# Will this change to a Trainium2 kernel pass its check?

The kernel runs 3 model parts in a row (gte, moonl, ernie) on the 8 cores of one Trainium2 chip. It is written with Tile and Bass and kept as a source tree under src/, which a build step joins into one file. The check builds it, runs it in the instruction-level simulator with the race detector on, and compares the outputs with a reference. The source before the change passes.

## The change

~~~diff
--- a/src/common/stream.py
+++ b/src/common/stream.py
@@ -1,16 +1,9 @@
 RING = 8
-IN_FLIGHT = 4
-PIECE = 512
-def first(nc, ring, loads):
+def issue(nc, ring, loads):
     for i, (_, dst, src) in enumerate(loads):
         if i >= RING:
             nc.sync.wait_ge(*there(ring, i - RING))
         nc.sync.dma_start(out=dst, in_=src).then_inc(ring[i % RING], 16)
-def issue(nc, ring, loads):
-    for i, (_, dst, src) in enumerate(loads):
-        if i >= IN_FLIGHT:
-            nc.sync.wait_ge(*there(ring, i - IN_FLIGHT))
-        nc.sync.dma_start(out=dst, in_=src, max_dma_last_dim=PIECE).then_inc(ring[i % RING], 16)
 def there(ring, i):
     return ring[i % RING], 16 * (i // RING + 1)
 def list_done(done, ring, loads):
@@ -18,7 +11,6 @@
         done.setdefault(there(ring, i), []).append(t[:])
 def by_rows(w):
     return w.rearrange("(c p) n -> p c n", p=128)
-def chunks(t, w):
-    rows = w.shape[0]
-    return [(t, t[0 : min(128, rows - r), r // 128, :], w[r : min(r + 128, rows), :]) for r in range(0, rows, 128)]
+def whole_weight(t, w):
+    return t, t[:], by_rows(w[:])
 
--- a/src/ernie/load.py
+++ b/src/ernie/load.py
@@ -4,16 +4,15 @@
 OP = mybir.AluOpType
 def angle_loads(p, ins):
     return [(p.cs, p.cs[i : i + 1, :], ins["ernie_" + n][:]) for i, n in enumerate(("cos", "sin"))]
-def cache_loads(t, cache):
-    halves = (slice(0, 6), slice(6, 11))
-    return [(t(u)[0], t(u)[1][:, j, :], cache[u, 0].rearrange("(p j) e -> p j e", p=128)[:, j, :]) for u in range(6) for j in halves]
+def of_sequence(cache, u):
+    return cache[u, 0].rearrange("(p j) e -> p j e", p=128)
 def key_loads(p, ins):
-    return cache_loads(lambda u: (p.k[u], p.k[u]), ins["ernie_k_past"])
+    return [(p.k[u], p.k[u][:], of_sequence(ins["ernie_k_past"], u)) for u in range(6)]
 def value_loads(p, ins):
-    return cache_loads(lambda u: (p.v, p.v[:, u]), ins["ernie_v_past"])
+    return [(p.v, p.v[:, u], of_sequence(ins["ernie_v_past"], u)) for u in range(6)]
 def weight_loads(p, ins, names):
     by_name = dict(q=p.wq, k=p.wk, v=p.wv, o=p.wo, gate=p.gate, up=p.up, down=p.down)
-    return [x for n in names for x in stream.chunks(by_name[n], ins["ernie_w_" + n])]
+    return [stream.whole_weight(by_name[n], ins["ernie_w_" + n]) for n in names]
 def build_turn(tc, nc, c, p, a, s):
     bank, done = a.bank_bf(7), {}
     with tc.tile_critical(name="ernie_turn", done=done):
--- a/src/gte/ffn.py
+++ b/src/gte/ffn.py
@@ -3,7 +3,7 @@
 from src.common.order import whole
 OP, ACT = mybir.AluOpType, mybir.ActivationFunctionType
 def loads(p, ins):
-    return [x for w, n in ((p.gate, "gate"), (p.up, "up"), (p.down, "down")) for x in stream.chunks(w, ins["gte_w_" + n])]
+    return [stream.whole_weight(w, ins["gte_w_" + n]) for w, n in ((p.gate, "gate"), (p.up, "up"), (p.down, "down"))]
 def gate_up(nc, p, a, s, f, piece):
     x = p.x1_all[piece][:].rearrange("p r (k i) -> p r k i", k=3)
     for i, w in enumerate((p.gate, p.up)):
--- a/src/gte/mix.py
+++ b/src/gte/mix.py
@@ -5,7 +5,7 @@
 ACT = mybir.ActivationFunctionType
 def loads(p, ins):
     by_group = ins["gte_w_o"][:].rearrange("(g f) n -> f g n", g=4)
-    return [(w, w[:, g, :], by_group[rows, g, :]) for w, rows in ((p.wo_a, slice(0, 128)), (p.wo_b, slice(128, 192))) for g in range(4)]
+    return [(p.wo_a, p.wo_a[:], by_group[0:128]), (p.wo_b, p.wo_b[:], by_group[128:192])]
 def scratch(p):
     return SimpleNamespace(zb=p.zb, c=p.c, sq=p.sq, r=p.r, n=p.n)
 def projection(nc, c, p, a, s, z):
--- a/src/gte/project.py
+++ b/src/gte/project.py
@@ -57,7 +57,6 @@
 def run(tc, nc, c, p, a, s, pid, loads):
     done = {}
     with tc.tile_critical(name="gte_project", done=done):
-        nc.sync.wait_ge(s.pe[0], 1)
         stream.issue(nc, s.load, loads)
         stream.list_done(done, s.load, loads)
         pack(nc, p, s)
--- a/src/gte/rows.py
+++ b/src/gte/rows.py
@@ -60,7 +60,7 @@
 def run(tc, nc, c, p, a, s, ins, pid):
     todo, done = loads(p, ins), {}
     with tc.tile_critical(name="gte_rows", done=done):
-        stream.first(nc, s.load, todo)
+        stream.issue(nc, s.load, todo)
         nc.gpsimd.memset(c.ones[:], 1.0).then_inc(s.pool[0], 1)
         nc.gpsimd.wait_ge(s.pool[0], 1)
         pick_diagonal = dict(pattern=[[-1, 128]], base=0, channel_multiplier=1)
--- a/src/moonl/load.py
+++ b/src/moonl/load.py
@@ -5,11 +5,15 @@
 OP = mybir.AluOpType
 def loads(p, ins):
     angles = [(p.cs, p.cs[:, i], ins["moonl_" + n][:].rearrange("(t p) e -> p t e", p=128)) for i, n in enumerate(("cos", "sin"))]
-    return angles + [x for w, n in ((p.wkv, "kv"), (p.wq, "q"), (p.lift, "lift")) for x in stream.chunks(w, ins["moonl_w_" + n])]
+    return angles + [stream.whole_weight(w, ins["moonl_w_" + n]) for w, n in ((p.wkv, "kv"), (p.wq, "q"), (p.lift, "lift"))]
 def ffn_loads(p, ins):
-    return [x for w, n in ((p.gate, "gate"), (p.up, "up"), (p.down, "down")) for x in stream.chunks(w, ins["moonl_w_" + n])]
+    down = ins["moonl_w_down"]
+    return [
+        stream.whole_weight(p.gate, ins["moonl_w_gate"]), stream.whole_weight(p.up, ins["moonl_w_up"]),
+        (p.down, p.down[:, 0:5, :], stream.by_rows(down[0:640, :])), (p.down, p.down[0:64, 5, :], down[640:704, :]),
+    ]
 def mix_loads(p, ins):
-    return stream.chunks(p.wo, ins["moonl_w_o"])
+    return [stream.whole_weight(p.wo, ins["moonl_w_o"])]
 def fold(nc, gain, p, s, w, n, out, count):
     parts = [t[:, :, 0:n] for t in p.scaled]
     for k in range(8):
--- a/src/schedule.py
+++ b/src/schedule.py
@@ -35,46 +35,47 @@
     gte_rows.run(tc, nc, c, g, a, s, ins, pid)
     consts.masks(tc, nc, c, s)
     gte_project.run(tc, nc, c, g, a, s, pid, gte_mix.loads(g, ins) + moonl_load.loads(m, ins) + consts.loads(c, ins))
-    gte_attend.run(tc, nc, c, g, a, s, gte_ffn.loads(g, ins) + ernie_load.angle_loads(e, ins))
+    wide, keys = moonl_load.ffn_loads(m, ins), ernie_load.key_loads(e, ins)
+    gte_attend.run(tc, nc, c, g, a, s, gte_ffn.loads(g, ins) + ernie_load.angle_loads(e, ins) + wide[0:1])
     for i in range(2):
         exchange.scatter(cc, i, g.mix[i][:], g.mix_send[i][:])
     moonl_load.spread_angles(tc, nc, m, s)
     consts.vector_columns(tc, nc, c, a, s)
     moonl_load.turn_angles(tc, nc, c, m, a, s)
-    wide = moonl_load.ffn_loads(m, ins)
-    gte_mix.run(tc, nc, c, g, a, s, pid, wide[0:8])
+    gte_mix.run(tc, nc, c, g, a, s, pid, wide[1:2])
     for q in range(2):
         exchange.scatter(cc, 2 + q, g.x1_all[q][:], g.x1_send[q][:])
     moonl_load.pack(tc, nc, c, m, s)
     ernie_load.build_turn(tc, nc, c, e, a, s)
-    gte_ffn.run(tc, nc, c, g, a, s, moonl_load.mix_loads(m, ins) + wide[8:16])
+    gte_ffn.run(tc, nc, c, g, a, s, moonl_load.mix_loads(m, ins) + keys[0:3])
     for q in range(3):
         exchange.scatter(cc, 4 + q, g.y_all[q][:], g.y_send[q][:])
-    gte_finish.run(tc, nc, c, g, a, s, wide[16:22])
+    gte_finish.run(tc, nc, c, g, a, s, wide[2:4])
     moonl_enter.run(tc, nc, c, m, a, s, g.y0, pid)
     for q in range(2):
         exchange.gather(cc, 7 + q, m.h_all[q][:], m.h[q][:].rearrange("p k i -> p (k i)"))
     exchange.gather(cc, 9, m.lk_all[:], m.lk[:].rearrange("p k i -> p (k i)"))
     gte_finish.rows(tc, nc, c, g, a, s)
     moonl_project.pads(tc, nc, m, s)
-    moonl_project.run(tc, nc, c, m, a, s, ernie_load.key_loads(e, ins) + ernie_load.weight_loads(e, ins, ("k", "v", "gate")))
+    ernie_load.turn_keys(tc, nc, c, e, a, s, (0,))
+    moonl_project.run(tc, nc, c, m, a, s, keys[3:6] + ernie_load.weight_loads(e, ins, ("k", "v", "gate", "q")))
     exchange.credit(cc, 22)
     exchange.to_first(tc, cc, 10, g.y0_all[:], g.y0_rows[:])
     moonl_attend.run(tc, nc, c, m, a, s, [])
     exchange.scatter(cc, 11, m.mix[:], m.mix_send[:])
-    ernie_load.turn_keys(tc, nc, c, e, a, s, (0, 1, 2))
+    ernie_load.turn_keys(tc, nc, c, e, a, s, (1, 2, 3))
     moonl_mix.run(tc, nc, c, m, a, s, g.y0)
     gte_finish.store(nc, g, outs[0])
     for q in range(2):
         exchange.scatter(cc, 12 + q, m.h2_all[q][:], m.h2_send[q][:])
-    ernie_load.turn_keys(tc, nc, c, e, a, s, (3, 4, 5))
-    moonl_ffn.run(tc, nc, m, a, s, ernie_load.weight_loads(e, ins, "q") + ernie_load.value_loads(e, ins))
+    ernie_load.turn_keys(tc, nc, c, e, a, s, (4, 5))
+    moonl_ffn.run(tc, nc, m, a, s, ernie_load.weight_loads(e, ins, "o") + ernie_load.value_loads(e, ins))
     for q in range(4):
         exchange.scatter(cc, 14 + q, m.y_all[q][:], m.y_send[q][:])
     moonl_finish.run(tc, nc, c, m, a, s, e.x_send)
     exchange.scatter(cc, 18, e.x_all[:], e.x_send[:])
     moonl_finish.rows(tc, nc, c, m, a, s)
-    ernie_enter.run(tc, nc, c, e, a, s, ernie_load.weight_loads(e, ins, ("o", "up", "down")))
+    ernie_enter.run(tc, nc, c, e, a, s, ernie_load.weight_loads(e, ins, ("up", "down")))
     exchange.credit(cc, 23)
     exchange.to_first(tc, cc, 19, m.y1_all[:], m.y1_rows[:])
     ernie_attend.run(tc, nc, c, e, a, s)
~~~

## Review

The change raises the in-flight limit of issue from four loads to eight, drops the row pieces from the load stream and reorders loads across stages in src/schedule.py. The first question is what the stage order of src/schedule.py is before the change.

~~~text
$ cat -n src/schedule.py | sed -n '1,80p'
1	from src.common import consts, exchange, sems
2	from src.common.arena import Arena
3	from src.ernie import attend as ernie_attend
4	from src.ernie import enter as ernie_enter
5	from src.ernie import ffn as ernie_ffn
6	from src.ernie import finish as ernie_finish
7	from src.ernie import load as ernie_load
8	from src.ernie import mix as ernie_mix
9	from src.ernie import plan as ernie_plan
10	from src.gte import attend as gte_attend
11	from src.gte import ffn as gte_ffn
12	from src.gte import finish as gte_finish
13	from src.gte import mix as gte_mix
14	from src.gte import plan as gte_plan
15	from src.gte import project as gte_project
16	from src.gte import rows as gte_rows
17	from src.moonl import attend as moonl_attend
18	from src.moonl import enter as moonl_enter
19	from src.moonl import ffn as moonl_ffn
20	from src.moonl import finish as moonl_finish
21	from src.moonl import load as moonl_load
22	from src.moonl import mix as moonl_mix
23	from src.moonl import plan as moonl_plan
24	from src.moonl import project as moonl_project
25	def run(tc, ins, outs):
26	    nc = tc.nc
27	    a, s = Arena(nc), sems.alloc(tc)
28	    c, g, m, e = consts.place(a), gte_plan.place(a), moonl_plan.place(a), ernie_plan.place(a)
29	    landing = [t[:] for t in (*g.mix, *g.x1_all, *g.y_all, g.y0_all, *m.h_all, m.lk_all, m.mix, *m.h2_all, *m.y_all, m.y1_all, e.x_all, e.z_all, e.y_all)]
30	    with tc.manual_schedule(), exchange.opened(tc, landing, 24) as cc:
31	        program(tc, nc, ins, outs, cc, a, s, c, g, m, e)
32	def program(tc, nc, ins, outs, cc, a, s, c, g, m, e):
33	    pid = nc.vector.partition_id()
34	    nc.scalar.preload_act_table_set("natural_log_exp_and_others")
35	    gte_rows.run(tc, nc, c, g, a, s, ins, pid)
36	    consts.masks(tc, nc, c, s)
37	    gte_project.run(tc, nc, c, g, a, s, pid, gte_mix.loads(g, ins) + moonl_load.loads(m, ins) + consts.loads(c, ins))
38	    gte_attend.run(tc, nc, c, g, a, s, gte_ffn.loads(g, ins) + ernie_load.angle_loads(e, ins))
39	    for i in range(2):
40	        exchange.scatter(cc, i, g.mix[i][:], g.mix_send[i][:])
41	    moonl_load.spread_angles(tc, nc, m, s)
42	    consts.vector_columns(tc, nc, c, a, s)
43	    moonl_load.turn_angles(tc, nc, c, m, a, s)
44	    wide = moonl_load.ffn_loads(m, ins)
45	    gte_mix.run(tc, nc, c, g, a, s, pid, wide[0:8])
46	    for q in range(2):
47	        exchange.scatter(cc, 2 + q, g.x1_all[q][:], g.x1_send[q][:])
48	    moonl_load.pack(tc, nc, c, m, s)
49	    ernie_load.build_turn(tc, nc, c, e, a, s)
50	    gte_ffn.run(tc, nc, c, g, a, s, moonl_load.mix_loads(m, ins) + wide[8:16])
51	    for q in range(3):
52	        exchange.scatter(cc, 4 + q, g.y_all[q][:], g.y_send[q][:])
53	    gte_finish.run(tc, nc, c, g, a, s, wide[16:22])
54	    moonl_enter.run(tc, nc, c, m, a, s, g.y0, pid)
55	    for q in range(2):
56	        exchange.gather(cc, 7 + q, m.h_all[q][:], m.h[q][:].rearrange("p k i -> p (k i)"))
57	    exchange.gather(cc, 9, m.lk_all[:], m.lk[:].rearrange("p k i -> p (k i)"))
58	    gte_finish.rows(tc, nc, c, g, a, s)
59	    moonl_project.pads(tc, nc, m, s)
60	    moonl_project.run(tc, nc, c, m, a, s, ernie_load.key_loads(e, ins) + ernie_load.weight_loads(e, ins, ("k", "v", "gate")))
61	    exchange.credit(cc, 22)
62	    exchange.to_first(tc, cc, 10, g.y0_all[:], g.y0_rows[:])
63	    moonl_attend.run(tc, nc, c, m, a, s, [])
64	    exchange.scatter(cc, 11, m.mix[:], m.mix_send[:])
65	    ernie_load.turn_keys(tc, nc, c, e, a, s, (0, 1, 2))
66	    moonl_mix.run(tc, nc, c, m, a, s, g.y0)
67	    gte_finish.store(nc, g, outs[0])
68	    for q in range(2):
69	        exchange.scatter(cc, 12 + q, m.h2_all[q][:], m.h2_send[q][:])
70	    ernie_load.turn_keys(tc, nc, c, e, a, s, (3, 4, 5))
71	    moonl_ffn.run(tc, nc, m, a, s, ernie_load.weight_loads(e, ins, "q") + ernie_load.value_loads(e, ins))
72	    for q in range(4):
73	        exchange.scatter(cc, 14 + q, m.y_all[q][:], m.y_send[q][:])
74	    moonl_finish.run(tc, nc, c, m, a, s, e.x_send)
75	    exchange.scatter(cc, 18, e.x_all[:], e.x_send[:])
76	    moonl_finish.rows(tc, nc, c, m, a, s)
77	    ernie_enter.run(tc, nc, c, e, a, s, ernie_load.weight_loads(e, ins, ("o", "up", "down")))
78	    exchange.credit(cc, 23)
79	    exchange.to_first(tc, cc, 19, m.y1_all[:], m.y1_rows[:])
80	    ernie_attend.run(tc, nc, c, e, a, s)
~~~

The stage order is printed: moonl gate moves from src/schedule.py line 45 to the stage of line 38, keys 0 to 2 move ahead of line 60, and turn_keys of sequence 0 moves before it. The ordering of loads moved earlier depends on where their destination tiles lie. The question here is what address each gte tile of src/gte/plan.py occupies.

~~~text
$ cat -n src/gte/plan.py | sed -n '1,80p'
1	from types import SimpleNamespace
2	from src.common.arena import BF, F32
3	def place(a):
4	    p = SimpleNamespace()
5	    p.wq = a.at("w0", 0, "gte_wq", [128, 6, 384])
6	    p.wk = a.at("w0", 4608, "gte_wk", [128, 6, 384])
7	    p.wv = a.at("w0", 9216, "gte_wv", [128, 6, 192])
8	    p.wo_a = a.at("w0", 11520, "gte_wo_a", [128, 4, 768])
9	    p.wo_b = a.at("w0", 17664, "gte_wo_b", [64, 4, 768])
10	    p.gate = a.at("w0", 23808, "gte_gate", [128, 6, 768])
11	    p.up = a.at("w0", 33024, "gte_up", [128, 6, 768])
12	    p.down = a.at("w0", 42240, "gte_down", [128, 6, 768])
13	    p.rows = a.at("kv", 0, "gte_rows", [128, 5, 768])
14	    p.cs = a.at("kv", 7680, "gte_cs", [128, 2, 5, 32])
15	    p.cs4 = a.at("kv", 8320, "gte_cs4", [128, 2, 5, 128])
16	    p.xt = a.at("kv", 10880, "gte_xt", [128, 6, 640])
17	    p.xq = a.at("kv", 18560, "gte_xq", [128, 6, 320])
18	    p.cst = a.at("kv", 22400, "gte_cst", [128, 2, 640])
19	    p.csq = a.at("kv", 24960, "gte_csq", [128, 2, 320])
20	    p.kt = [a.at("kv", 26240 + 1280 * i, f"gte_kt{i}", [128, 640]) for i in range(2)]
21	    p.va = a.at("kv", 28800, "gte_va", [128, 5, 3, 128])
22	    p.brow = a.at("kv", 32640, "gte_brow", [1, 2, 384])
23	    p.bv = a.at("kv", 34176, "gte_bv", [1, 192])
24	    p.bcol = a.at("kv", 34560, "gte_bcol", [128, 6], F32)
25	    p.xown = a.at("kv", 34592, "gte_xown", [128, 6, 80])
26	    p.pt = [a.at("act", 3200 * i, f"gte_pt{i}", [128, 5, 320]) for i in range(3)]
27	    p.rec = [a.at("act", 9600 + 1280 * h, f"gte_rec{h}", [64, 320], F32) for h in range(3)]
28	    p.diag = [a.at("act", 13440 + 640 * i, f"gte_diag{i}", [128, 320]) for i in range(3)]
29	    p.negm = a.at("act", 15360, "gte_negm", [128, 16], F32)
30	    p.qz = [a.at("act", 15424 + 640 * h, f"gte_qz{h}", [128, 320]) for h in range(3)]
31	    p.mix_send = [a.at("act", 17344, "gte_mix_send0", [128, 8, 40]), a.at("act", 17984, "gte_mix_send1", [64, 8, 40])]
32	    p.t = [a.at("act", 18624 + 1280 * i, f"gte_t{i}", [128, 320], F32) for i in range(4)]
33	    p.mix = [a.at("rx", 17408, "gte_mix0", [128, 8, 40]), a.at("rx", 18048, "gte_mix1", [64, 8, 40])]
34	    p.zb = a.at("act", 23744, "gte_zb", [128, 6, 80])
35	    p.c = a.at("act", 24704, "gte_c", [128, 6, 80], F32)
36	    p.sq = a.at("act", 26624, "gte_sq", [128, 6, 80])
37	    p.r = a.at("act", 27584, "gte_r", [128, 80], F32)
38	    p.n = a.at("act", 27904, "gte_n", [128, 6, 80], F32)
39	    p.x1 = a.at("act", 29824, "gte_x1", [128, 6, 80])
40	    p.x1_send = [a.at("act", 30784 + 1920 * q, f"gte_x1_send{q}", [128, 8, 120]) for q in range(2)]
41	    p.y0 = a.at("act", 34624, "gte_y0", [128, 6, 80])
42	    p.y0_all = a.at("w0", 43008, "gte_y0_all", [80, 8, 768])
43	    p.y0_rows = a.at("act", 35584, "gte_y0_rows", [80, 768])
44	    p.x1_all = [a.at("rx", 1920 * q, f"gte_x1_all{q}", [128, 8, 120]) for q in range(2)]
45	    p.act = [a.at("act", 1280 * i, f"gte_act{i}", [128, 320], F32) for i in range(2)]
46	    p.hid = a.at("act", 2560, "gte_hid", [128, 6, 320])
47	    p.y_send = [a.at("act", 6400 + 1280 * q, f"gte_y_send{q}", [128, 8, 80]) for q in range(3)]
48	    p.y_all = [a.at("rx", 4096 + 1280 * q, f"gte_y_all{q}", [128, 8, 80]) for q in range(3)]
49	    return p
~~~

The moonl gate, up and down loads move or change shape in the change. The question here is at what addresses src/moonl/plan.py places these weights and which other moonl tiles share those bytes.

~~~text
$ cat -n src/moonl/plan.py | sed -n '1,80p'
1	from types import SimpleNamespace
2	from src.common.arena import BF, F32
3	def place(a):
4	    p = SimpleNamespace()
5	    p.wq = a.at("w1", 0, "moonl_wq", [128, 8, 192])
6	    p.wq4 = a.at("w1", 3072, "moonl_wq4", [128, 6, 256])
7	    p.wkv = a.at("w1", 6144, "moonl_wkv", [128, 8, 288])
8	    p.wkv4 = a.at("w1", 10752, "moonl_wkv4", [128, 6, 320])
9	    p.lift = a.at("w1", 14592, "moonl_lift", [128, 2, 256])
10	    p.lift4 = a.at("w1", 15616, "moonl_lift4", [128, 2, 256])
11	    p.gate = a.at("w1", 16640, "moonl_gate", [128, 8, 704])
12	    p.up = a.at("w1", 27904, "moonl_up", [128, 8, 704])
13	    p.down = a.at("w1", 39168, "moonl_down", [128, 6, 1024])
14	    p.wo = a.at("w0", 0, "moonl_wo", [128, 8, 1024])
15	    p.scaled = [a.at("act", 18624 + 2304 * i, f"moonl_scaled{i}", [128, 2, 288], F32) for i in range(2)]
16	    p.cs = a.at("act", 37120, "moonl_cs", [128, 2, 4, 16])
17	    p.cs8 = a.at("act", 37376, "moonl_cs8", [128, 2, 4, 128])
18	    p.cos = a.at("act", 39424, "moonl_cos", [128, 512])
19	    p.sin = a.at("act", 40448, "moonl_sin", [128, 512])
20	    p.lk = a.at("act", 41472, "moonl_lk", [128, 3, 64])
21	    p.sq = a.at("act", 23744, "moonl_sq", [128, 8, 64])
22	    p.r = a.at("act", 24768, "moonl_r", [128, 64], F32)
23	    p.h = [a.at("act", 25024 + 384 * q, f"moonl_h{q}", [128, 3, 64]) for q in range(2)]
24	    p.lg = a.at("act", 25792, "moonl_lg", [128, 2, 64], F32)
25	    p.kt_own = [a.at("act", 26304 + 256 * i, f"moonl_kt_own{i}", [32, 64], F32) for i in range(2)]
26	    p.h_all = [a.at("rx", 8192 + 3072 * q, f"moonl_h_all{q}", [128, 8, 192]) for q in range(2)]
27	    p.lk_all = a.at("rx", 14336, "moonl_lk_all", [128, 8, 192])
28	    p.qt = [a.at("act", 1024 * h, f"moonl_qt{h}", [128, 512]) for h in range(2)]
29	    p.kt = [a.at("act", 2048 + 1024 * h, f"moonl_kt{h}", [128, 512]) for h in range(2)]
30	    p.t = [a.at("act", 4096 + 2048 * i, f"moonl_t{i}", [64, 512], F32) for i in range(2)]
31	    p.va = a.at("act", 8192, "moonl_va", [128, 4, 2, 128])
32	    p.pt = [a.at("act", 10240 + 2560 * h, f"moonl_pt{h}", [128, 1280]) for h in range(2)]
33	    p.diag = [a.at("act", 15360 + 1024 * h, f"moonl_diag{h}", [128, 512]) for h in range(2)]
34	    p.negm = a.at("act", 17408, "moonl_negm", [128, 8], F32)
35	    p.rec = [a.at("act", 17472 + 2048 * h, f"moonl_rec{h}", [64, 2, 256], F32) for h in range(2)]
36	    p.mix_send = a.at("act", 41856, "moonl_mix_send", [128, 8, 64])
37	    p.mix = a.at("rx", 17408, "moonl_mix", [128, 8, 64])
38	    p.z = a.at("act", 4096, "moonl_z", [128, 8, 64], F32)
39	    p.zg = a.at("act", 6144, "moonl_zg", [128, 8, 64], F32)
40	    p.h2 = a.at("act", 8192, "moonl_h2", [128, 8, 64])
41	    p.h2_send = [a.at("act", 26816 + 2048 * q, f"moonl_h2_send{q}", [128, 8, 128]) for q in range(2)]
42	    p.h2_all = [a.at("rx", 2048 * q, f"moonl_h2_all{q}", [128, 8, 128]) for q in range(2)]
43	    p.act = [a.at("act", 17472 + 1024 * i, f"moonl_act{i}", [128, 256], F32) for i in range(2)]
44	    p.hid = a.at("act", 19520, "moonl_hid", [128, 6, 256])
45	    p.y_send = [a.at("act", 10240 + 1024 * q, f"moonl_y_send{q}", [128, 8, 64]) for q in range(4)]
46	    p.y_all = [a.at("rx", 4096 + 1024 * q, f"moonl_y_all{q}", [128, 8, 64]) for q in range(4)]
47	    p.y1 = a.at("act", 22592, "moonl_y1", [128, 8, 64])
48	    p.y1_all = a.at("w1", 16640, "moonl_y1_all", [64, 8, 1024])
49	    p.y1_rows = a.at("act", 0, "moonl_y1_rows", [64, 1024])
50	    return p
~~~

Ernie keys 0 to 2 and the q and o weights move to earlier stages in the change. The question here is at what addresses src/ernie/plan.py places k, wq, wo, v and the other weights.

~~~text
$ cat -n src/ernie/plan.py | sed -n '1,80p'
1	from types import SimpleNamespace
2	from src.common.arena import BF, F32
3	def place(a):
4	    p = SimpleNamespace()
5	    p.wq = a.at("w0", 16384, "ernie_wq", [128, 8, 1024])
6	    p.wk = a.at("w0", 32768, "ernie_wk", [128, 8, 128])
7	    p.wv = a.at("w0", 34816, "ernie_wv", [128, 8, 128])
8	    p.wo = a.at("w1", 0, "ernie_wo", [128, 8, 1024])
9	    p.gate = a.at("w0", 36864, "ernie_gate", [128, 8, 384])
10	    p.up = a.at("w0", 43008, "ernie_up", [128, 8, 384])
11	    p.down = a.at("w0", 49152, "ernie_down", [128, 3, 1024])
12	    p.v = a.at("kv", 0, "ernie_v", [128, 6, 11, 128])
13	    p.kt = a.at("kv", 16896, "ernie_kt", [128, 6, 1408])
14	    p.k = [a.at("kv", 2816 * u, f"ernie_k{u}", [128, 11, 128]) for u in range(6)]
15	    p.x_send = a.at("act", 28416, "ernie_x_send", [128, 8, 48])
16	    p.x_all = a.at("rx", 8192, "ernie_x_all", [128, 8, 48])
17	    p.sq = a.at("act", 29184, "ernie_sq", [128, 8, 24])
18	    p.r = a.at("act", 29568, "ernie_r", [128, 24], F32)
19	    p.xg = a.at("act", 29664, "ernie_xg", [128, 8, 6], F32)
20	    p.h = a.at("act", 29856, "ernie_h", [128, 8, 6])
21	    p.qk = a.at("act", 29952, "ernie_qk", [128, 54])
22	    p.qkr = a.at("act", 30080, "ernie_qkr", [128, 54])
23	    p.vn = a.at("act", 30208, "ernie_vn", [128, 6], F32)
24	    p.top = a.at("act", 30240, "ernie_top", [128, 48])
25	    p.top2 = a.at("act", 30336, "ernie_top2", [128, 48])
26	    p.negm = a.at("act", 30432, "ernie_negm", [48, 1], F32)
27	    p.diag = a.at("act", 30464, "ernie_diag", [48, 48])
28	    p.pt = a.at("act", 30560, "ernie_pt", [128, 6, 11, 8])
29	    p.pn, p.tot, p.rec, p.o, p.o2 = (a.at("act", 31616 + 192 * i, f"ernie_{n}", [128, 48], F32) for i, n in enumerate(("pn", "tot", "rec", "o", "o2")))
30	    p.mix = a.at("act", 32576, "ernie_mix", [128, 48])
31	    p.z_part = a.at("act", 32672, "ernie_z_part", [128, 48], F32)
32	    p.z_all = a.at("rx", 8960, "ernie_z_all", [128, 8, 48], F32)
33	    p.z = a.at("act", 32864, "ernie_z", [128, 8, 24], F32)
34	    p.zg = a.at("act", 33632, "ernie_zg", [128, 8, 24], F32)
35	    p.h2 = a.at("act", 34400, "ernie_h2", [128, 8, 24])
36	    p.act = a.at("act", 34784, "ernie_act", [128, 72], F32)
37	    p.hid = a.at("act", 35072, "ernie_hid", [128, 3, 24])
38	    p.y_part = a.at("act", 35232, "ernie_y_part", [128, 192])
39	    p.y_all = a.at("rx", 10496, "ernie_y_all", [128, 8, 192])
40	    p.y2 = a.at("act", 35616, "ernie_y2", [128, 8, 24])
41	    p.y2_rows = a.at("act", 36096, "ernie_y2_rows", [24, 1024])
42	    p.cs = a.at("const", 2720, "ernie_cs", [2, 64])
43	    p.cs2 = a.at("const", 2848, "ernie_cs2", [2, 128])
44	    p.cols = a.at("const", 3104, "ernie_cols", [128, 2], F32)
45	    p.turn_a = a.at("const", 3136, "ernie_turn_a", [128, 128])
46	    return p
~~~

The plans show ernie k at kv 0 to 16896 over gte rows, cs, cs4 and xt; ernie kt from kv 16896 over gte xq, cst and kt; ernie wo at w1 0 over moonl wq to lift4. The key and value loads and turn_keys are in src/ernie/load.py, which the change edits. The question here is what turn_keys waits on, which semaphores, banks and tiles it uses, and whether its count depends on the call order.

~~~text
$ cat -n src/ernie/load.py | sed -n '1,70p'
1	from concourse import mybir
2	from src.common import stream
3	from src.common.order import whole
4	OP = mybir.AluOpType
5	def angle_loads(p, ins):
6	    return [(p.cs, p.cs[i : i + 1, :], ins["ernie_" + n][:]) for i, n in enumerate(("cos", "sin"))]
7	def cache_loads(t, cache):
8	    halves = (slice(0, 6), slice(6, 11))
9	    return [(t(u)[0], t(u)[1][:, j, :], cache[u, 0].rearrange("(p j) e -> p j e", p=128)[:, j, :]) for u in range(6) for j in halves]
10	def key_loads(p, ins):
11	    return cache_loads(lambda u: (p.k[u], p.k[u]), ins["ernie_k_past"])
12	def value_loads(p, ins):
13	    return cache_loads(lambda u: (p.v, p.v[:, u]), ins["ernie_v_past"])
14	def weight_loads(p, ins, names):
15	    by_name = dict(q=p.wq, k=p.wk, v=p.wv, o=p.wo, gate=p.gate, up=p.up, down=p.down)
16	    return [x for n in names for x in stream.chunks(by_name[n], ins["ernie_w_" + n])]
17	def build_turn(tc, nc, c, p, a, s):
18	    bank, done = a.bank_bf(7), {}
19	    with tc.tile_critical(name="ernie_turn", done=done):
20	        pairs = p.cs2[:].rearrange("p (i two) -> p i two", two=2)
21	        for side in range(2):
22	            last = nc.vector.tensor_copy(pairs[:, :, side], p.cs[:])
23	        last.then_inc(s.dve[0], 1)
24	        nc.tensor.wait_ge(s.dve[0], 1)
25	        nc.tensor.transpose(bank[:, 0:2], p.cs2[:], c.ident[0:2, 0:2]).then_inc(s.pe[0], 1)
26	        nc.vector.wait_ge(s.pe[0], 1)
27	        nc.vector.tensor_copy(p.cols[:], bank[:, 0:2]).then_inc(s.dve[0], 1)
28	        nc.vector.wait_ge(s.dve[0], 2)
29	        nc.vector.tensor_scalar(p.turn_a[:], c.swap_signed[:], p.cols[:, 1:2], None, OP.mult).then_inc(s.dve[0], 1)
30	        nc.vector.wait_ge(s.dve[0], 3)
31	        nc.vector.scalar_tensor_tensor(c.turn[:], c.ident[:], p.cols[:, 0:1], p.turn_a[:], OP.mult, OP.add).then_inc(s.dve[0], 1)
32	        done[(s.pe[0], 1)] = whole(p.cs2, c.ident, a.pair[3])
33	        done[(s.dve[0], 4)] = whole(p.cs, p.cs2, p.cols, p.turn_a, c.swap_signed, c.ident, c.turn, a.pair[3])
34	def turn_keys(tc, nc, c, p, a, s, seqs):
35	    done, n = {}, len(seqs)
36	    with tc.tile_critical(name="ernie_keys", done=done):
37	        for i, u in enumerate(seqs):
38	            both = a.pair[2 + i % 2][:].bitcast(p.kt.dtype)
39	            if i >= 2:
40	                nc.tensor.wait_ge((s.dve[0], s.act[0])[i % 2], i // 2)
41	            for j in range(11):
42	                last = nc.tensor.transpose(both[:, 128 * j : 128 * j + 128], p.k[u][:, j, :], c.ident[:])
43	            last.then_inc(s.pe[0], 1)
44	            if i % 2:
45	                nc.scalar.wait_ge(s.pe[0], i + 1)
46	                nc.scalar.copy(p.kt[:, u, :], both[:, 0:1408]).then_inc(s.act[0], 1)
47	            else:
48	                nc.vector.wait_ge(s.pe[0], i + 1)
49	                nc.vector.tensor_copy(p.kt[:, u, :], both[:, 0:1408]).then_inc(s.dve[0], 1)
50	        done[(s.pe[0], n)] = whole(*(p.k[u] for u in seqs), c.ident, *a.pair[2 : 2 + min(2, n)])
51	        done[(s.dve[0], (n + 1) // 2)] = whole(p.kt, a.pair[2])
52	        if n > 1:
53	            done[(s.act[0], n // 2)] = whole(p.kt, a.pair[3])
~~~

The done tables in src/ernie/load.py name semaphore values that later stages depend on. The question here is which pages of docs/ speak of tile_critical or of done.

~~~text
$ grep -rnE 'tile_critical|done=|manual_schedule' docs
(library or docs, not printed)
~~~

The grep points to docs/trainium-docs/programming-models/02-tile.md lines 118 to 184. The question is where a section's data waits stand.

~~~text
$ cat -n docs/trainium-docs/programming-models/02-tile.md | sed -n '118,186p'
(library or docs, not printed)
~~~

For sections with done=, page 02-tile.md says that Tile holds a body's instruction until earlier work on its tensors is done, and that this core's increments of a listed semaphore wait for the previous section's count; between the instructions of one body Tile adds no waits. The gte_ffn stage now issues moonl wo and three keys while its own body runs. The question here is which tiles the body of src/gte/ffn.py touches and what its done table lists.

~~~text
$ cat -n src/gte/ffn.py | sed -n '1,75p'
1	from concourse import mybir
2	from src.common import clock, stream
3	from src.common.order import whole
4	OP, ACT = mybir.AluOpType, mybir.ActivationFunctionType
5	def loads(p, ins):
6	    return [x for w, n in ((p.gate, "gate"), (p.up, "up"), (p.down, "down")) for x in stream.chunks(w, ins["gte_w_" + n])]
7	def gate_up(nc, p, a, s, f, piece):
8	    x = p.x1_all[piece][:].rearrange("p r (k i) -> p r k i", k=3)
9	    for i, w in enumerate((p.gate, p.up)):
10	        for k in range(3):
11	            last = nc.tensor.matmul(a.bank(2 * (f % 2) + i)[:, 0:320], w[:, 3 * piece + k, 128 * f : 128 * f + 128], x[:, :, k, :], start=k == piece == 0, stop=k == 2 and piece == 1)
12	        if piece:
13	            last.then_inc(s.pe[0], 1)
14	def hidden(nc, p, a, s):
15	    for f, piece in ((0, 0), (1, 0), (0, 1), (1, 1)):
16	        gate_up(nc, p, a, s, f, piece)
17	    for f in range(6):
18	        if f >= 2:
19	            nc.tensor.wait_ge(s.dve[0], f - 1)
20	            for piece in range(2):
21	                gate_up(nc, p, a, s, f, piece)
22	            nc.scalar.wait_ge(s.dve[0], f - 1)
23	        gate, up = (a.bank(2 * (f % 2) + i)[:, 0:320] for i in range(2))
24	        nc.scalar.wait_ge(s.pe[0], 2 * f + 1)
25	        nc.scalar.activation(p.act[f % 2][:], gate, ACT.Gelu_apprx_tanh).then_inc(s.act[0], 1)
26	        nc.vector.wait_ge(s.act[0], f + 1)
27	        nc.vector.wait_ge(s.pe[0], 2 * f + 2)
28	        nc.vector.tensor_tensor(p.hid[:, f, :], p.act[f % 2][:], up, OP.mult).then_inc(s.dve[0], 1)
29	def parts(nc, p, a, s):
30	    for m in range(6):
31	        out = a.bank(4 + m % 4)[:, 0:320]
32	        if m >= 4:
33	            nc.tensor.wait_ge((s.dve[1], s.act[1])[m % 2], 1)
34	        for f in range(6):
35	            if m == 0:
36	                nc.tensor.wait_ge(s.dve[0], f + 1)
37	            last = nc.tensor.matmul(out, p.down[:, f, 128 * m : 128 * m + 128], p.hid[:, f, :], start=f == 0, stop=f == 5)
38	        last.then_inc(s.pe[1], 1)
39	        to = p.y_send[m // 2][:].rearrange("p s (m i) -> p s m i", m=2)[:, :, m % 2, :]
40	        src = out.rearrange("p (s i) -> p s i", s=8)
41	        if m % 2:
42	            nc.scalar.wait_ge(s.pe[1], m + 1)
43	            nc.scalar.copy(to, src).then_inc(s.act[1], 1)
44	        else:
45	            nc.vector.wait_ge(s.pe[1], m + 1)
46	            nc.vector.tensor_copy(to, src).then_inc(s.dve[1], 1)
47	def run(tc, nc, c, p, a, s, loads):
48	    done = {}
49	    with tc.tile_critical(name="gte_ffn", done=done):
50	        clock.keep(nc, c, a.bank(4), 9)
51	        nc.sync.wait_ge(s.pe[0], 1)
52	        stream.issue(nc, s.load, loads)
53	        stream.list_done(done, s.load, loads)
54	        hidden(nc, p, a, s)
55	        nc.scalar.preload_act_table_set("natural_log_exp_and_others")
56	        parts(nc, p, a, s)
57	        done[(s.pe[0], 12)] = whole(p.gate, p.up, *p.x1_all, *a.pair[0:2])
58	        done[(s.pe[1], 6)] = whole(p.down, p.hid, c.ones, *a.pair[2:4])
59	        done[(s.act[0], 6)] = whole(*p.act, *a.pair[0:2])
60	        done[(s.dve[0], 6)] = whole(*p.act, p.hid, *a.pair[0:2])
61	        for q in range(3):
62	            done[(s.act[1], q + 1)] = whole(p.y_send[q])
63	            done[(s.dve[1], q + 1)] = whole(p.y_send[q])
64	        done[(s.act[1], 3)] += whole(*a.pair[2:4])
65	        done[(s.dve[1], 3)] += whole(*a.pair[2:4])
~~~

src/gte/ffn.py touches no kv tile, so keys 0 to 2 meet no alias inside that body. Early turn_keys of sequence 0 writes kv 16896 to 19712, over the end of gte xt and the start of xq; its whole tile kt also overlays cst, csq, kt, va and part of brow. Early keys write over rows, cs, cs4. The question here is which done entries of src/gte list those tiles.

~~~text
$ grep -rnE 'done\[|list_done|stream\.issue|wait_critical' src/gte
src/gte/mix.py:39:        stream.issue(nc, s.load, loads)
src/gte/mix.py:40:        stream.list_done(done, s.load, loads)
src/gte/mix.py:46:        done[(s.pe[1], 1)] = whole(p.mix[1])
src/gte/mix.py:47:        done[(s.pe[0], 3)] = whole(c.ident, c.ones, p.xown, p.wo_a, p.wo_b, *p.mix, p.zb, p.sq, *a.pair[0:2])
src/gte/mix.py:48:        done[(s.act[0], 4)] = whole(p.zb, p.c, p.sq, p.r, c.eps_gte, *a.pair[0:2])
src/gte/mix.py:49:        done[(s.dve[1], 1)] = whole(p.xown, p.xt)
src/gte/mix.py:50:        done[(s.act[1], 1)] = whole(p.x1_send[0])
src/gte/mix.py:51:        done[(s.act[1], 2)] = whole(p.x1_send[1], p.x1)
src/gte/mix.py:52:        done[(s.dve[0], 8)] = whole(p.x1_send[0])
src/gte/mix.py:53:        done[(s.dve[0], 9)] = whole(p.n, p.c, p.r, p.x1, p.x1_send[1], c.cols, *a.pair[0:2])
src/gte/project.py:61:        stream.issue(nc, s.load, loads)
src/gte/project.py:62:        stream.list_done(done, s.load, loads)
src/gte/project.py:77:        done[(s.pe[0], 6)] = whole(p.wk, p.wq, p.xt, p.xq, *a.pair[0:3])
src/gte/project.py:78:        done[(s.dve[0], 4)] = whole(*a.pair[0:2])
src/gte/project.py:79:        done[(s.dve[0], 6)] = whole(p.cst, p.csq, a.pair[2])
src/gte/project.py:80:        done[(s.pe[1], 1)] = whole(p.brow, c.ones, a.pair[3])
src/gte/project.py:81:        done[(s.dve[3], 8)] = whole(p.wk, p.brow)
src/gte/project.py:82:        done[(s.pool[2], 4)] = whole(p.wq)
src/gte/project.py:83:        done[(s.pe[2], 2)] = whole(p.cs4, c.ident, *a.pair[2:4])
src/gte/project.py:84:        done[(s.act[0], 4)] = whole(p.cst, *a.pair[2:4])
src/gte/project.py:85:        done[(s.dve[2], 2)] = whole(p.bcol, p.csq, a.pair[3])
src/gte/project.py:86:        done[(s.dve[1], 1)] = whole(p.qz[0])
src/gte/project.py:87:        done[(s.dve[1], 2)] = whole(p.qz[1], *p.t)
src/gte/project.py:88:        done[(s.pool[0], 2)] = whole(p.kt[0], *p.t)
src/gte/project.py:89:        done[(s.pool[1], 1)] = whole(p.va)
src/gte/rows.py:72:        stream.list_done(done, s.load, todo)
src/gte/rows.py:73:        done[(s.pool[0], 5)] = whole(c.ones, c.ident, p.cs, p.cs4)
src/gte/rows.py:74:        done[(s.pe[0], 5)] = whole(p.rows, c.ident, c.ones, *a.pair)
src/gte/rows.py:75:        done[(s.act[0], 2)] = whole(p.xt, a.pair[1], a.pair[0])
src/gte/rows.py:76:        done[(s.dve[0], 3)] = whole(p.xt, *a.pair[0:3])
src/gte/rows.py:77:        done[(s.dve[1], 1)] = whole(p.xq)
src/gte/rows.py:78:        done[(s.dve[2], 5)] = whole(*p.qz, p.kt[1], p.negm)
src/gte/finish.py:12:        stream.issue(nc, s.load, loads)
src/gte/finish.py:13:        stream.list_done(done, s.load, loads)
src/gte/finish.py:23:        done[(s.dve[1], 1)] = whole(p.y0_all)
src/gte/finish.py:24:        done[(s.pe[0], 3)] = whole(c.ident, c.ones, p.x1, *p.y_all, p.zb, p.sq, *a.pair[0:2])
src/gte/finish.py:25:        done[(s.act[0], 4)] = whole(p.zb, p.c, p.sq, p.r, c.eps_gte, *a.pair[0:2])
src/gte/finish.py:26:        done[(s.dve[0], 7)] = whole(p.n, p.c, p.r, p.y0, c.cols, *a.pair[0:2])
src/gte/finish.py:36:        done[(s.pe[0], 1)] = whole(p.y0, c.ident, a.pair[3])
src/gte/finish.py:37:        done[(s.dve[0], 1)] = whole(p.y0_rows, a.pair[3])
(65 lines in all)
~~~

Tile listings in src/gte cover xt, cst, csq, cs4 and brow. The question is what the body of src/moonl/ffn.py touches beside ernie wo and v.

~~~text
$ cat -n src/moonl/ffn.py | sed -n '1,75p'
1	from concourse import mybir
2	from src.common import stream
3	from src.common.order import whole
4	from src.moonl.config import CHUNKS
5	OP, ACT = mybir.AluOpType, mybir.ActivationFunctionType
6	def gate_up(nc, p, a, s, f, piece):
7	    x, n = p.h2_all[piece][:].rearrange("p r (k i) -> p r k i", k=4), CHUNKS[f]
8	    for i, w in enumerate((p.gate, p.up)):
9	        for k in range(4):
10	            out = a.bank(2 * (f % 2) + i)[0:n, 0:256]
11	            last = nc.tensor.matmul(out, w[:, 4 * piece + k, 128 * f : 128 * f + n], x[:, :, k, :], start=k == piece == 0, stop=k == 3 and piece == 1)
12	        if piece:
13	            last.then_inc(s.pe[0], 1)
14	def hidden(nc, p, a, s):
15	    for f, piece in ((0, 0), (1, 0), (0, 1), (1, 1)):
16	        gate_up(nc, p, a, s, f, piece)
17	    for f, n in enumerate(CHUNKS):
18	        if f >= 2:
19	            nc.tensor.wait_ge(s.dve[0], f - 1)
20	            for piece in range(2):
21	                gate_up(nc, p, a, s, f, piece)
22	            nc.scalar.wait_ge(s.dve[0], f - 1)
23	        gate, up = (a.bank(2 * (f % 2) + i)[0:n, 0:256] for i in range(2))
24	        nc.scalar.wait_ge(s.pe[0], 2 * f + 1)
25	        nc.scalar.activation(p.act[f % 2][0:n, :], gate, ACT.Silu).then_inc(s.act[0], 1)
26	        nc.vector.wait_ge(s.act[0], f + 1)
27	        nc.vector.wait_ge(s.pe[0], 2 * f + 2)
28	        nc.vector.tensor_tensor(p.hid[0:n, f, :], p.act[f % 2][0:n, :], up, OP.mult).then_inc(s.dve[0], 1)
29	def parts(nc, p, a, s):
30	    for m in range(8):
31	        out = a.bank(4 + m % 4)[:, 0:256]
32	        if m >= 4:
33	            nc.tensor.wait_ge((s.dve[1], s.act[1])[m % 2], m // 2 - 1)
34	        for f in range(6):
35	            if m == 0:
36	                nc.tensor.wait_ge(s.dve[0], f + 1)
37	            last = nc.tensor.matmul(out, p.down[:, f, 128 * m : 128 * m + 128], p.hid[:, f, :], start=f == 0, stop=f == 5)
38	        last.then_inc(s.pe[1], 1)
39	        to = p.y_send[m // 2][:].rearrange("p s (m i) -> p s m i", m=2)[:, :, m % 2, :]
40	        src = out.rearrange("p (s i) -> p s i", s=8)
41	        if m % 2:
42	            nc.scalar.wait_ge(s.pe[1], m + 1)
43	            nc.scalar.copy(to, src).then_inc(s.act[1], 1)
44	        else:
45	            nc.vector.wait_ge(s.pe[1], m + 1)
46	            nc.vector.tensor_copy(to, src).then_inc(s.dve[1], 1)
47	def run(tc, nc, p, a, s, loads):
48	    done = {}
49	    with tc.tile_critical(name="moonl_ffn", done=done):
50	        nc.vector.memset(p.hid[64:128, 5, :], 0.0)
51	        nc.sync.wait_ge(s.pe[0], 1)
52	        stream.issue(nc, s.load, loads)
53	        stream.list_done(done, s.load, loads)
54	        hidden(nc, p, a, s)
55	        nc.scalar.preload_act_table_set("natural_log_exp_and_others")
56	        parts(nc, p, a, s)
57	        done[(s.pe[0], 12)] = whole(p.gate, p.up, *p.h2_all, *a.pair[0:2])
58	        done[(s.pe[1], 8)] = whole(p.down, p.hid, *a.pair[2:4])
59	        done[(s.act[0], 6)] = whole(*p.act, *a.pair[0:2])
60	        done[(s.dve[0], 6)] = whole(*p.act, p.hid, *a.pair[0:2])
61	        for q in range(4):
62	            done[(s.act[1], q + 1)] = whole(p.y_send[q])
63	            done[(s.dve[1], q + 1)] = whole(p.y_send[q])
64	        done[(s.act[1], 4)] += whole(*a.pair[2:4])
65	        done[(s.dve[1], 4)] += whole(*a.pair[2:4])
~~~

The early turn_keys of sequence 0 follows gte_finish and moonl_enter and writes PSUM pair 2. The question here is which pairs and tiles src/moonl/enter.py touches, and at what done values wkv4 and the pairs are listed.

~~~text
$ cat -n src/moonl/enter.py | sed -n '1,80p'
1	from concourse import bass, mybir
2	from src.common import consts, norm
3	from src.common.order import whole
4	from src.moonl.config import FOLD
5	OP, ACT = mybir.AluOpType, mybir.ActivationFunctionType
6	def normed(nc, c, p, a, s, y0):
7	    x, stat = y0[:, :, 0:64], a.bank(0)[:, 0:64]
8	    nc.scalar.activation(p.sq[:, 0:6, :], x, ACT.Square).then_inc(s.act[0], 1)
9	    nc.tensor.wait_ge(s.act[0], 1)
10	    norm.sum_features(nc, c, stat, p.sq, FOLD).then_inc(s.pe[0], 1)
11	    nc.scalar.wait_ge(s.pe[0], 1)
12	    norm.rsqrt(nc, s, p.r[:], stat, c.eps_wide[:], 1)
13	    nc.vector.wait_ge(s.act[0], 3)
14	    for q in range(2):
15	        nc.vector.tensor_tensor(p.h[q][:], x[:, 3 * q : 3 * q + 3], norm.over_chunks(p.r[:], 3), OP.mult).then_inc(s.dve[0], 1)
16	def latents(nc, c, p, a, s, pid):
17	    down, stat = a.bank(4)[:, 0:192].rearrange("p (m r) -> p m r", m=3), a.bank(6)[:, 0:64]
18	    own = bass.ds(64 * pid, 64)
19	    nc.tensor.wait_ge(s.dve[0], 2)
20	    for m, (lo, hi) in enumerate(((0, 128), (128, 256), (256, 320))):
21	        for k in range(6):
22	            last = nc.tensor.matmul(down[0 : hi - lo, m, :], p.wkv4[:, k, lo:hi], p.h[k // 3][:, k % 3, :], start=m == k == 0, stop=k == 5, skip_group_check=True)
23	    last.then_inc(s.pe[0], 1)
24	    nc.scalar.wait_ge(s.pe[0], 2)
25	    nc.scalar.activation(p.sq[:, 0:2, :], down[:, 0:2, :], ACT.Square).then_inc(s.act[0], 1)
26	    nc.tensor.wait_ge(s.act[0], 4)
27	    norm.sum_features(nc, c, stat, p.sq, (0, 1)).then_inc(s.pe[0], 1)
28	    nc.vector.wait_ge(s.act[0], 4)
29	    nc.vector.tensor_tensor(p.lg[:], down[:, 0:2], norm.over_rows(consts.columns(c, "moonl_g_c"), 64), OP.mult).then_inc(s.dve[0], 1)
30	    nc.vector.tensor_tensor(p.kt_own[0][:], down[0:32, 2, :], p.cos[0:32, own], OP.mult).then_inc(s.dve[0], 1)
31	    nc.vector.tensor_tensor(p.kt_own[1][:], down[32:64, 2, :], p.sin[32:64, own], OP.mult).then_inc(s.dve[0], 1)
32	    nc.vector.wait_ge(s.dve[0], 5)
33	    nc.vector.tensor_tensor(p.lk[0:32, 2, :], p.kt_own[0][:], p.kt_own[1][:], OP.add).then_inc(s.dve[0], 1)
34	    nc.scalar.wait_ge(s.pe[0], 3)
35	    norm.rsqrt(nc, s, p.r[:], stat, c.eps_latent[:], 4)
36	    nc.vector.wait_ge(s.act[0], 6)
37	    for k in range(2):
38	        nc.vector.tensor_tensor(p.lk[:, k, :], p.lg[:, k, :], p.r[:], OP.mult).then_inc(s.dve[0], 1)
39	def run(tc, nc, c, p, a, s, y0, pid):
40	    done = {}
41	    with tc.tile_critical(name="moonl_enter", done=done):
42	        normed(nc, c, p, a, s, y0)
43	        latents(nc, c, p, a, s, pid)
44	        done[(s.pe[0], 3)] = whole(c.ones, p.sq, p.wkv4, *p.h, a.pair[0], *a.pair[2:4])
45	        done[(s.act[0], 6)] = whole(y0, p.sq, p.r, c.eps_wide, c.eps_latent, a.pair[0], *a.pair[2:4])
46	        done[(s.dve[0], 1)] = whole(p.h[0])
47	        done[(s.dve[0], 2)] = whole(y0, p.h[1])
48	        done[(s.dve[0], 8)] = whole(p.lk, p.lg, p.r, *p.kt_own, p.cos, p.sin, c.cols, a.pair[2])
~~~

The attend stage of gte now issues moonl gate as well, and the ernie kt tile overlays gte va and gte kt. The question here is which kv tiles the body of src/gte/attend.py reads and at what done values they are listed.

~~~text
$ cat -n src/gte/attend.py | sed -n '84,160p'
84	    stt(t[1][0:64, :], third[64:128], b[64:128, 1:2], cs[64:128, 1, cols], OP.add, OP.mult).then_inc(s.dve[3], 1)
85	    if what == "k":
86	        nc.gpsimd.wait_ge(s.dve[3], 2 * g + 2)
87	        nc.gpsimd.tensor_tensor(p.kt[1][0:64, cols], t[0][0:64, :], t[1][0:64, :], OP.add).then_inc(s.pool[0], 1)
88	    else:
89	        nc.vector.wait_ge(s.dve[3], 6)
90	        nc.vector.tensor_tensor(p.qz[2][0:64, :], t[0][0:64, :], t[1][0:64, :], OP.add).then_inc(s.dve[3], 1)
91	def maxima(nc, c, p, a, s):
92	    for n in range(10):
93	        if n < 9:
94	            rows = TILE_ROWS[n % 3]
95	            nc.vector.wait_ge(s.pe[0], n + 1)
96	            nc.vector.tensor_reduce(p.negm[0:rows, n : n + 1], a.pair[n % 2][0:rows, 0:640], AX.X, OP.max, negate=True).then_inc(s.dve[0], 1)
97	        if n >= 1:
98	            h, i = (n - 1) // 3, (n - 1) % 3
99	            nc.vector.wait_ge(s.dve[0], n)
100	            out = p.diag[h][:, TILE_COL[i] : TILE_COL[i] + TILE_ROWS[i]]
101	            nc.vector.tensor_scalar(out, c.ident[:, 0 : TILE_ROWS[i]], p.negm[:, n - 1 : n], None, OP.mult).then_inc(s.dve[1], 1)
102	        if 1 <= n <= 3:
103	            late_turn(nc, p, a, s, n - 1)
104	        if n == 8:
105	            scaled(nc, p, a, s, 0)
106	    for k in range(1, 4):
107	        scaled(nc, p, a, s, k)
108	def weights(nc, p, a, s):
109	    values(nc, p, a, s, 0)
110	    for n in range(9):
111	        h, i = n // 3, n % 3
112	        nc.scalar.wait_ge(s.pe[1], n + 1)
113	        out = p.pt[h][:, :, TILE_COL[i] : TILE_COL[i] + TILE_ROWS[i]]
114	        nc.scalar.activation(out, turned_tile(a, n), ACT.Exp, scale=SCALE).then_inc(s.act[0], 1)
115	        if n in (1, 2):
116	            values(nc, p, a, s, n)
117	        for k in ((0,) if n == 4 else (1,) if n == 6 else (2, 3) if n == 8 else ()):
118	            h, tiles, bank, cols = PARTS[k]
119	            nc.scalar.wait_ge(s.pe[2], tiles)
120	            nc.scalar.activation(p.rec[h][:, cols], a.bank(bank)[64:128, cols], ACT.Ln).then_inc(s.act[1], 1)
121	            nc.scalar.wait_ge(s.act[1], 2 * k + 1)
122	            nc.scalar.activation(p.rec[h][:, cols], p.rec[h][:, cols], ACT.Exp, scale=-1.0).then_inc(s.act[1], 1)
123	def values(nc, p, a, s, n):
124	    j = 2 * n
125	    tiles = min(2, 5 - j)
126	    nc.scalar.wait_ge(s.pe[3], LATE_COUNT[n + 3])
127	    src = a.bank(LATE_BANK[n + 3])[:, 0 : 256 * tiles].rearrange("p (j n) -> p j n", j=tiles)[:, :, 0:192].rearrange("p j (h e) -> p j h e", h=3)
128	    nc.scalar.copy(p.va[:, j : j + tiles, :, 0:64], src).then_inc(s.act[2], 1)
129	def scaled(nc, p, a, s, k):
130	    h, _, bank, cols = PARTS[k]
131	    nc.vector.wait_ge(s.act[1], 2 * k + 2)
132	    out = p.mix_send[h // 2][64 * (h % 2) : 64 * (h % 2) + 64].rearrange("p s i -> p (s i)")
133	    nc.vector.tensor_tensor(out[:, cols], a.bank(bank)[0:64, cols], p.rec[h][:, cols], OP.mult).then_inc(s.dve[2], 1)
134	def run(tc, nc, c, p, a, s, loads):
135	    done = {}
136	    with tc.tile_critical(name="gte_attend", done=done):
137	        stream.issue(nc, s.load, loads)
138	        stream.list_done(done, s.load, loads)
139	        matmuls(nc, c, p, a, s)
140	        maxima(nc, c, p, a, s)
141	        weights(nc, p, a, s)
142	        done[(s.pe[0], 9)] = whole(*p.qz, *p.kt, *a.pair[0:2])
143	        done[(s.pe[1], 9)] = whole(*p.qz, *p.kt, c.ones, *p.diag, *a.pair[0:3])
144	        done[(s.pe[2], 9)] = whole(p.va, *p.pt, a.pair[3])
145	        done[(s.pe[3], 6)] = whole(p.wk, p.wq, p.wv, p.xt, p.xq, p.bv, *a.pair[2:4])
146	        done[(s.dve[0], 9)] = whole(p.negm, *a.pair[0:2])
147	        done[(s.dve[1], 9)] = whole(c.ident, p.negm, *p.diag)
148	        done[(s.dve[2], 2)] = whole(p.mix_send[0])
149	        done[(s.dve[2], 4)] = whole(p.mix_send[1], *p.rec, a.pair[3])
150	        done[(s.dve[3], 7)] = whole(p.bcol, p.cst, p.csq, *p.t, p.qz[2], a.pair[3])
151	        done[(s.pool[0], 2)] = whole(p.kt[1], *p.t)
152	        done[(s.act[0], 9)] = whole(*p.pt, *a.pair[0:3])
153	        done[(s.act[1], 8)] = whole(*p.rec, a.pair[3])
154	        done[(s.act[2], 3)] = whole(p.va, *a.pair[2:4])
~~~

The last lines answer the open questions: beside its loads, src/moonl/ffn.py touches no tile of kv or w1 below 16640, moonl_enter lists pair 2, and gte_attend lists gte kt and va. Tile shapes come from the plans; input shapes and src/moonl/attend.py were not read. What does the check on the changed kernel show?

## Verdict

1. The change issues whole-weight DMAs (moonl down in two parts), up to eight in flight, drops one sync wait in src/gte/project.py, and moves loads and the turning of key sequences 0 and 3 earlier.
2. Semaphore race: stream.py still waits for load i-8 on the same ring slot. For sections with done=, page 02-tile.md lines 157 and 147 make this core's increments of a listed semaphore wait for the previous section's count, and count listed values from the section's entry. Closed.
3. Overwrites: keys 0-2 (kv 0-8448) overlay gte rows, cs and cs4, listed in rows.py 73-74 and project.py 83. The tile kt (kv 16896-33792), of which the early call writes 16896-19712, overlays xq, cst, csq, kt, va and brow and the end of xt, listed in project.py 77-89, attend.py 142-154 and mix.py 49. Page line 154 orders, at section edges, accesses to tensors that alloc_sbuf_tensor_at put on shared bytes under different names; gte/ffn.py and moonl/ffn.py touch no destination of their own new loads. Closed.
4. Landing: y0_all starts at w0 43008, where ernie gate ends; y1_all starts at w1 16640, above wo. Closed.
5. PSUM: turn_keys(0) uses pair 2, listed in moonl/enter.py 44-48; its done values for one sequence are 1 and 1. Closed.
6. Queue order: the moved PE work waits for keys issued in an earlier section. Closed.
7. Weighs most: shapes of whole_weight, likely exact; input shapes were not read, so this stays open but small.

Forecast: passes.

## The check

~~~text
tile_stack_gte_moonl_ernie.py: 35 modules, 1667 lines
Relative error of output 0 in the simulator: 3.588e-03
Relative error of output 1 in the simulator: 6.526e-03
Relative error of output 2 in the simulator: 8.407e-03
1 passed
~~~

## What the pass rests on

The check passed, with relative errors printed for all three outputs. The candidate for what carries safety is the ring wait in src/common/stream.py, since issue may now have eight loads in flight instead of four. The question is how the changed file states that wait, line by line.

~~~text
$ cat -n src/common/stream.py | sed -n '1,20p'
1	RING = 8
2	def issue(nc, ring, loads):
3	    for i, (_, dst, src) in enumerate(loads):
4	        if i >= RING:
5	            nc.sync.wait_ge(*there(ring, i - RING))
6	        nc.sync.dma_start(out=dst, in_=src).then_inc(ring[i % RING], 16)
7	def there(ring, i):
8	    return ring[i % RING], 16 * (i // RING + 1)
9	def list_done(done, ring, loads):
10	    for i, (t, _, _) in enumerate(loads):
11	        done.setdefault(there(ring, i), []).append(t[:])
12	def by_rows(w):
13	    return w.rearrange("(c p) n -> p c n", p=128)
14	def whole_weight(t, w):
15	    return t, t[:], by_rows(w[:])
~~~

Nothing printed so far shows what the simulator does if a second DMA may increment a semaphore before the first DMA on it has finished. The question here is where the library names SemaphoreRace.

~~~text
$ grep -rnE 'SemaphoreRace|semaphore race' lib/concourse
(library or docs, not printed)
~~~

The changed src/common/stream.py waits at lines 4 and 5 for load i-8 before load i reuses its ring slot; the grep named SemaphoreRace in race_detector.pyi line 42 and timeline_sim.py line 193, without its conditions. The question is what the check reports when lines 4 and 5 are taken away.

The wait of src/common/stream.py lines 4 and 5 keeps at most one load in flight on each ring slot, now that up to eight loads run together. The list of src/gte/rows.py line 12 has 5 + 1 + 2 + 1 + 2 + 2 = 13 loads, so loads 8 to 12 reuse slots 0 to 4. Without the wait, the tensor engine's wait at src/gte/rows.py line 32 for row loads 0 to 4 at count 16 can be met partly by increments of loads 8 to 12. The race detector should then refuse the run.

~~~diff
--- a/src/common/stream.py
+++ b/src/common/stream.py
@@ -1,8 +1,6 @@
 RING = 8
 def issue(nc, ring, loads):
     for i, (_, dst, src) in enumerate(loads):
-        if i >= RING:
-            nc.sync.wait_ge(*there(ring, i - RING))
         nc.sync.dma_start(out=dst, in_=src).then_inc(ring[i % RING], 16)
 def there(ring, i):
     return ring[i % RING], 16 * (i // RING + 1)
~~~

The kernel should build, and the simulator should stop with SemaphoreRace on a load semaphore of slots 0 to 4 in the gte_rows section, likely at the tensor engine's wait for a row load.

~~~text
tile_stack_gte_moonl_ernie.py: 35 modules, 1665 lines
E   concourse.bass_interp.WorkerRaceCondition: Worker process crashed during simulation: 1 (exit code 1), 2 (exit code 1), 3 (exit code 1), 4 (exit code 1), 5 (exit code 1), 6 (exit code 1), 7 (exit code 1), 8 (exit code 1)
E   Worker 1 raised bass_rust.SemaphoreRace: PE (I-330) waits for semaphore $116 load0 >= 16, which can be met by SP (I-296) (incremented it to 16) and also by SP (I-304) (incremented it to 32): on hardware the wait may pass after either.
E   (The other workers' errors are in this exception's `raised`, and on stderr.)
1 failed
~~~

## Why

In the changed src/common/stream.py, issue waits for load i-8 before load i reuses its slot among the eight load semaphores. With that wait the kernel passed; without it, worker 1 raised SemaphoreRace: a PE wait for load0 >= 16 could be met by the SP increment to 16 or by the one to 32. That is likely the wait of src/gte/rows.py line 32, in a section that, by the diff, already had this ring wait through first. So the runs do not isolate the raise from four to eight in the other lists, the whole-weight loads, the moved loads, the earlier turn_keys or the dropped wait on s.pe[0] in src/gte/project.py. In gte_rows, reusing a load semaphore after a wait for the load eight places earlier held, before the change and with it; the run without that wait failed, likely in that section.

Read before the verdict: src/schedule.py:1-80, src/gte/plan.py:1-80, src/moonl/plan.py:1-80, src/ernie/plan.py:1-80, src/ernie/load.py:1-70, docs/trainium-docs/programming-models/02-tile.md:118-186, src/gte/ffn.py:1-75, src/moonl/ffn.py:1-75, src/moonl/enter.py:1-80, src/gte/attend.py:84-160.
